# Will this change to a Trainium2 kernel pass its check?

The kernel runs 3 model parts in a row (pythia1b, helium, granmoe) on the 8 cores of one Trainium2 chip. It is written with Tile and Bass and kept as a source tree under src/, which a build step joins into one file. The check builds it, runs it in the instruction-level simulator with the race detector on, and compares the outputs with a reference. The source before the change passes.

## The change

~~~diff
--- a/src/granmoe/attend.py
+++ b/src/granmoe/attend.py
@@ -49,7 +49,7 @@
         k.release(bank, ready)
 def mix(k, bank):
     k.bank(bank)
-    k.hold(k.pe, k.values_made)
+    k.hold(k.pe, *k.values_made)
     out, p = k.a.f32(bank, P, 48), k.a["g_p"]
     for pair in range(PAIRS):
         for lane in range(LANES):
--- a/src/granmoe/prepare.py
+++ b/src/granmoe/prepare.py
@@ -34,13 +34,13 @@
     k.keys_repeated = k.done("pool", k.pool.tensor_copy(k.a["keys_t"][:, :, PAST:], k.a["keys_t"][:, :, : COLUMNS - PAST]))
 def clear_parts(k):
     k.parts_cleared = k.done("dve", k.dve.memset(k.a["recv_z"], 0.0))
-def sort_values(k, lanes):
-    k.hold(k.dve, k.loaded["v_stage"])
-    if LANES - 1 in lanes:
-        k.settle("dve", k.dve.memset(k.a["v_past"][64 : NEW + 1, LANES - 1, :], 0.0))
-    for lane in lanes:
-        source = k.a["v_stage"].rearrange("p b (l e) -> p l b e", l=LANES)[:, lane]
-        k.values_made = k.done("dve", k.dve.tensor_copy(k.a["v_past"][:ROWS, lane].rearrange("p (b e) -> p b e", b=SEQS), source))
+def clear_new_value(k):
+    k.value_cleared = k.settle("dve", k.dve.memset(k.a["v_past"][64 : NEW + 1, LANES - 1, :], 0.0))
+def sort_values(k, engine, lane):
+    on, copy = (k.dve, k.dve.tensor_copy) if engine == "dve" else (k.act, k.act.copy)
+    k.hold(on, k.loaded["v_stage"], k.value_cleared)
+    source = k.a["v_stage"].rearrange("p b (l e) -> p l b e", l=LANES)[:, lane]
+    return k.done(engine, copy(k.a["v_past"][:ROWS, lane].rearrange("p (b e) -> p b e", b=SEQS), source))
 def _turned(k, w, out):
     by_cos, by_sin = (k.a["f_tmp"][:, n, :].rearrange("p (d h e) -> p d h e", d=TILES, h=2) for n in range(2))
     k.hold(k.dve, k.now("dve"))
--- a/src/helium/body.py
+++ b/src/helium/body.py
@@ -3,12 +3,11 @@
 from src.granmoe import prepare
 from src.helium import down, gate_up, norm
 from src.pythia1b import finish
-SORT_AT = {4: (0, 1), 5: (2, 3)}
 def gate_and_up(k):
     k.act.preload_act_table_set("natural_log_exp_and_others")
     k.joined, k.squared = [None] * 7, [None, None]
     k.hold(k.act, arrival(k, "y"), sent(k, "part_b"))
-    k.h_in_ready += [norm.scale_input(k, d) for d in range(4, 16)]
+    k.h_in_ready += [norm.scale_input(k, d) for d in range(len(k.h_in_ready), 16)]
     for half in range(2):
         norm.squares(k, half)
     for f in range(7):
@@ -20,8 +19,7 @@
         gate_up.join(k, f, banks, gated, upped)
         if f == 1:
             k.piece_b = rows_from_tiles(k, "own_b", "piece_b", 6, "dve", k.folded_b)
-        if f in SORT_AT:
-            prepare.sort_values(k, SORT_AT[f])
+            prepare.clear_new_value(k)
     k.gate_up_done = k.now("pe")
 def down_first(k):
     prepare.clear_parts(k)
--- a/src/pythia1b/second.py
+++ b/src/pythia1b/second.py
@@ -14,11 +14,13 @@
         mlp.gelu(k, f, 0, f % 4, mlp.up(k, f, 0, f % 4))
     k.up_done = k.now("pe")
 def down_first_half(k):
+    k.h_in_ready = []
     for d in range(16):
         bank = d % 4
-        if d == 14:
+        if d in (13, 15):
             k.hold(k.dve, arrival(k, "y"))
-            k.h_in_ready = [norm.scale_input(k, n) for n in range(4)]
+            first = len(k.h_in_ready)
+            k.h_in_ready += [norm.scale_input(k, n) for n in range(first, first + 5)]
         mlp.keep_part(k, d, "send_a", bank, mlp.down(k, d, 0, bank))
     k.parts_a = (k.now("act"), k.now("dve"))
     k.down_a_done = k.now("pe")
--- a/src/schedule.py
+++ b/src/schedule.py
@@ -38,9 +38,9 @@
     projections = load.projections(k)
     k.stream.feed(projections[:1], k.loaded["x0"])
     k.stream.feed(projections[1:2], k.loaded["x1"])
-    k.stream.feed(projections[2:] + load.up(k))
+    k.stream.feed(projections[2:])
     vectors.load_rest(k)
-    k.stream.feed(load.out(k) + g_load.projections(k) + g_load.past(k, "k_past", "k_past"))
+    k.stream.feed(load.up(k) + load.out(k) + g_load.projections(k) + g_load.past(k, "k_past", "k_past"))
     prompt.front(k)
     prompt.projections(k)
     up = h_load.up_low(k) + h_load.up_high(k)
@@ -52,11 +52,12 @@
     exchange.scatter_parts(k, "part_b", "send_b", "recv_b", *k.parts_b)
     second.turn_keys(k)
     exchange.signal(k, "turned", k.keys_read)
+    k.stream.feed(up[1:2], arrival(k, "part_b"), exchange.sent(k, "part_b"))
     prepare.repeat_keys(k)
     k.folded_b = finish.fold(k, 1, "b", 4)
     exchange.gather(k, "y", exchange.flat(k.a["own_b"]), k.a["recv_y"], k.folded_b, arrival(k, "turned"))
     second.up_first_half(k)
-    k.stream.feed(up[1:] + h_load.down(k), arrival(k, "y"), exchange.sent(k, "y"), k.up_done)
+    k.stream.feed(up[2:] + h_load.down(k), arrival(k, "y"), exchange.sent(k, "y"), k.up_done)
     second.down_first_half(k)
     k.stream.feed(g_load.past(k, "v_past", "v_stage") + g_load.output(k), k.down_a_done)
     exchange.scatter_parts(k, "part_a", "send_a", "recv_a", *k.parts_a)
@@ -68,7 +69,9 @@
     exchange.gather(k, "x", k.a["send_x"], k.a["recv_x"], k.shared, k.parts_cleared)
     h_body.down_lane(k, 0)
     exchange.scatter_lane(k, "part_h0", "send_h", 0, "recv_h0", *k.parts_h, arrival(k, "gated"))
+    k.values_made = [prepare.sort_values(k, engine, lane) for engine, lane in (("dve", 0), ("dve", 1), ("act", 2))]
     h_body.down_lane(k, 1)
+    k.values_made.append(prepare.sort_values(k, "act", 3))
     exchange.scatter_lane(k, "part_h1", "send_h", 1, "recv_h1", *k.parts_h)
     k.piece_a = rows_from_tiles(k, "own_a", "piece_a", 3, "act", k.folded_a)
     exchange.to_root(k, [exchange.rows_job(k, "rows_a", "piece_a", "rows_a", k.piece_a)])
~~~

## Review

The diff moves weight feeds, scaled-input steps and value sorting in src/schedule.py and the files it calls. Starting from its hunks in src/schedule.py: what is the full order of steps, feeds and exchanges around them, and where are k.h_in_ready and k.values_made used or set there?

~~~text
$ cat -n src/schedule.py | sed -n '20,99p'
20	        section.finish("x w_v w_q w_k h_a h_m", k.up_done)
21	        section.finish("w_gate", k.gate_up_done)
22	        store.rows_landed(k, section, "rows_b", "rows_b")
23	        section.finish("rows_a", k.piece_a)
24	    store.prompt_rows(k, 1, "rows_b")
25	    with k.open("rows") as section:
26	        store.rows_landed(k, section, "rows_a", "rows_a")
27	    store.prompt_rows(k, 0, "rows_a")
28	    with k.open("final"):
29	        g_finish.fold(k, 1)
30	        exchange.all_sent(k)
31	    store.decoded(k)
32	    with k.open("last") as section:
33	        store.rows_landed(k, section, "rows_h", "rows_h")
34	    store.helium_rows(k)
35	def layer_one(k):
36	    vectors.load_gains(k)
37	    k.stream.feed(load.prompt(k))
38	    projections = load.projections(k)
39	    k.stream.feed(projections[:1], k.loaded["x0"])
40	    k.stream.feed(projections[1:2], k.loaded["x1"])
41	    k.stream.feed(projections[2:] + load.up(k))
42	    vectors.load_rest(k)
43	    k.stream.feed(load.out(k) + g_load.projections(k) + g_load.past(k, "k_past", "k_past"))
44	    prompt.front(k)
45	    prompt.projections(k)
46	    up = h_load.up_low(k) + h_load.up_high(k)
47	    k.stream.feed(h_load.gate(k) + up[:1], k.k_filled)
48	    prompt.attention_and_up(k)
49	    k.hold(k.pool, k.softmax_done)
50	    project.clear(k)
51	    prompt.down_second_half(k)
52	    exchange.scatter_parts(k, "part_b", "send_b", "recv_b", *k.parts_b)
53	    second.turn_keys(k)
54	    exchange.signal(k, "turned", k.keys_read)
55	    prepare.repeat_keys(k)
56	    k.folded_b = finish.fold(k, 1, "b", 4)
57	    exchange.gather(k, "y", exchange.flat(k.a["own_b"]), k.a["recv_y"], k.folded_b, arrival(k, "turned"))
58	    second.up_first_half(k)
59	    k.stream.feed(up[1:] + h_load.down(k), arrival(k, "y"), exchange.sent(k, "y"), k.up_done)
60	    second.down_first_half(k)
61	    k.stream.feed(g_load.past(k, "v_past", "v_stage") + g_load.output(k), k.down_a_done)
62	    exchange.scatter_parts(k, "part_a", "send_a", "recv_a", *k.parts_a)
63	def layer_two(k):
64	    h_body.gate_and_up(k)
65	    exchange.to_root(k, [exchange.rows_job(k, "rows_b", "piece_b", "rows_b", k.piece_b, arrival(k, "part_a"))])
66	    exchange.signal(k, "gated", k.gate_up_done)
67	    h_body.down_first(k)
68	    exchange.gather(k, "x", k.a["send_x"], k.a["recv_x"], k.shared, k.parts_cleared)
69	    h_body.down_lane(k, 0)
70	    exchange.scatter_lane(k, "part_h0", "send_h", 0, "recv_h0", *k.parts_h, arrival(k, "gated"))
71	    h_body.down_lane(k, 1)
72	    exchange.scatter_lane(k, "part_h1", "send_h", 1, "recv_h1", *k.parts_h)
73	    k.piece_a = rows_from_tiles(k, "own_a", "piece_a", 3, "act", k.folded_a)
74	    exchange.to_root(k, [exchange.rows_job(k, "rows_a", "piece_a", "rows_a", k.piece_a)])
75	def layer_three(k):
76	    g_body.decode(k)
77	    z = ("z", [(lambda rank: k.a["recv_z"][:, rank, :], k.a["g_part"])], (k.part_z,))
78	    exchange.to_root(k, [z, exchange.rows_job(k, "rows_h", "piece_h", "rows_h", k.piece_h)])
~~~

Lines 35 to 78 show the step order; k.values_made and k.h_in_ready are not used in them. Hazards: the early up[1:2] feed may overwrite live bytes; scaled inputs in down_first_half may do so too; v_past may overlap a live tile. From those names: where are the tiles placed, and who uses k.h_in_ready and k.values_made?

~~~text
$ grep -rnE 'v_past|v_stage|h_in|h_u|w_up|values_made|send_b|recv_b|keys_read|recv_y|up_low|up_high' src
src/main.py:14:        "pythia1b_w_up": COLUMNS, "pythia1b_b_up": VECTOR, "pythia1b_w_down": ROWS, "pythia1b_b_down": VECTOR,
src/main.py:15:        "helium_w_gate": COLUMNS, "helium_w_up": COLUMNS, "helium_w_down": ROWS,
src/main.py:17:        "granmoe_k_past": HEADS, "granmoe_v_past": HEADS,
src/schedule.py:46:    up = h_load.up_low(k) + h_load.up_high(k)
src/schedule.py:52:    exchange.scatter_parts(k, "part_b", "send_b", "recv_b", *k.parts_b)
src/schedule.py:54:    exchange.signal(k, "turned", k.keys_read)
src/schedule.py:57:    exchange.gather(k, "y", exchange.flat(k.a["own_b"]), k.a["recv_y"], k.folded_b, arrival(k, "turned"))
src/schedule.py:61:    k.stream.feed(g_load.past(k, "v_past", "v_stage") + g_load.output(k), k.down_a_done)
src/pythia1b/mlp.py:8:    w = by_tile(k.a["w_up"], LANES)
src/pythia1b/mlp.py:12:        k.hold(k.pe, k.loaded[f"w_up{d // 4}"], k.h_m_ready[d])
src/pythia1b/plan.py:10:    ("w_up", "w2", 0, (P, 2, 8192), BF16, "front", "up"),
src/pythia1b/plan.py:23:    ("send_b", "act", 21504, (P, TILES, HALF), BF16, "down_b", "fold"),
src/pythia1b/plan.py:24:    ("recv_b", "act", 27648, (P, 8, 2 * HALF), BF16, "down_b", "fold"),
src/pythia1b/plan.py:30:    ("recv_y", "act", 39936, (P, 8, 2 * HALF), BF16, "down_b", "decode"),
src/pythia1b/prompt.py:71:        mlp.keep_part(k, d, "send_b", bank, mlp.down(k, d, 1, bank))
src/pythia1b/load.py:13:    w = rows_by_block(k.ins["pythia1b_w_up"], 2, LANES)
src/pythia1b/load.py:15:    return [(f"w_up{i}", k.a["w_up"][:, block, cols], w[:, block, cols]) for i, (block, cols) in enumerate(parts)]
src/pythia1b/second.py:21:            k.h_in_ready = [norm.scale_input(k, n) for n in range(4)]
src/granmoe/project.py:14:    tiles = k.a["recv_y"].rearrange("p i (j t) -> p i j t", j=2)[:, 0:4, :, 168:192]
src/granmoe/plan.py:7:    ("v_stage", "w3", 28672, (ROWS, SEQS, LANES * HEAD), BF16, "gate_up", "gate_up"),
src/granmoe/plan.py:8:    ("v_past", "w3", 16384, (NEW + 1, LANES, SEQS * HEAD), BF16, "gate_up", "decode"),
src/granmoe/prepare.py:25:    k.keys_read = k.done("pe", last)
src/granmoe/prepare.py:26:    return k.keys_read
src/granmoe/prepare.py:38:    k.hold(k.dve, k.loaded["v_stage"])
src/granmoe/prepare.py:40:        k.settle("dve", k.dve.memset(k.a["v_past"][64 : NEW + 1, LANES - 1, :], 0.0))
src/granmoe/prepare.py:42:        source = k.a["v_stage"].rearrange("p b (l e) -> p l b e", l=LANES)[:, lane]
src/granmoe/prepare.py:43:        k.values_made = k.done("dve", k.dve.tensor_copy(k.a["v_past"][:ROWS, lane].rearrange("p (b e) -> p b e", b=SEQS), source))
src/granmoe/attend.py:52:    k.hold(k.pe, k.values_made)
src/granmoe/attend.py:57:            v, weights = k.a["v_past"][:rows, lane, P * pair : P * (pair + 1)], p[:rows, lane, 4 * pair : 4 * pair + 4]
src/helium/body.py:11:    k.h_in_ready += [norm.scale_input(k, d) for d in range(4, 16)]
src/helium/body.py:16:        gated, upped = gate_up.product(k, "w_gate", f, banks[0]), gate_up.product(k, "h_up", f, banks[1])
src/helium/norm.py:8:    y, gain = k.a["recv_y"][:, i, j * HALF : (j + 1) * HALF], k.a["gains"][:, GAIN_H + d : GAIN_H + d + 1]
src/helium/norm.py:9:    return k.done("dve", k.dve.tensor_scalar(k.a["h_in"][:, d, :], y, gain, None, ALU.mult))
src/helium/norm.py:12:    y = k.a["recv_y"][:, cores, :].rearrange("p r (j t) -> p r j t", j=2)
src/helium/plan.py:6:    ("h_up_lo", "w1", 28160, (P, 5, 2 * HIDDEN), BF16, "attend", "gate_up"),
src/helium/plan.py:7:    ("h_up_hi", "w1", 49152, (P, 3, 2 * HIDDEN), BF16, "down_a", "gate_up"),
src/helium/plan.py:10:    ("h_in", "act", 27648, (P, TILES, HALF), BF16, "gate_up", "gate_up"),
src/helium/load.py:11:def up_low(k):
src/helium/load.py:12:    return _blocks(k, "w_up", "h_up_lo", 0, 2, 3)
src/helium/load.py:13:def up_high(k):
(45 lines in all)
~~~

The grep put v_past at w3 16384, v_stage at w3 28672, h_in and recv_b both at act 27648, recv_y at act 39936 and h_up_hi at w1 49152, with a k.h_in_ready list. Following src/pythia1b/plan.py: which tiles lie on those bytes and during which sections?

~~~text
$ cat -n src/pythia1b/plan.py | sed -n '1,70p'
1	from src.common.arena import BF16, F32
2	from src.common.shapes import HALF, OWN, P, T, TILES
3	BUFFERS = [
4	    ("x", "w1", 0, (P, 3, 2048), BF16, "front", "front"),
5	    ("w_v", "w1", 12288, (P, 2, 2048), BF16, "front", "qk"),
6	    ("w_q", "w1", 20480, (P, 2, 2048), BF16, "front", "qk"),
7	    ("w_k", "w1", 28672, (P, 2, 2048), BF16, "front", "qk"),
8	    ("h_a", "w1", 36864, (P, TILES, T), BF16, "front", "qk"),
9	    ("h_m", "w1", 49152, (P, TILES, T), BF16, "front", "up"),
10	    ("w_up", "w2", 0, (P, 2, 8192), BF16, "front", "up"),
11	    ("w_o", "w3", 0, (P, 2, 2048), BF16, "front", "down_a"),
12	    ("w_down", "w3", 8192, (P, 8, 2048), BF16, "front", "down_a"),
13	    ("hid", "act", 0, (P, 8, T), BF16, "attend", "down_a"),
14	    ("q_t", "act", 6144, (P, 2, T), BF16, "qk", "attend"),
15	    ("k_t", "act", 7680, (P, 2, T), BF16, "qk", "attend"),
16	    ("junk", "act", 12288, (P, 2048), BF16, "front", "front"),
17	    ("v_r", "act", 13824, (P, 3, OWN), BF16, "qk", "attend"),
18	    ("probs", "act", 11520, (P, 3, T), BF16, "attend", "attend"),
19	    ("probs_t", "act", 9216, (P, 3, T), BF16, "attend", "attend"),
20	    ("mix_t", "act", 15360, (P, 2, T), BF16, "attend", "down_a"),
21	    ("rope_tab", "act", 16896, (64, 2, T), BF16, "front", "attend"),
22	    ("rope_tmp", "act", 18432, (64, 2, T), F32, "qk", "attend"),
23	    ("send_b", "act", 21504, (P, TILES, HALF), BF16, "down_b", "fold"),
24	    ("recv_b", "act", 27648, (P, 8, 2 * HALF), BF16, "down_b", "fold"),
25	    ("send_a", "act", 6144, (P, TILES, HALF), BF16, "down_a", "gate_up"),
26	    ("recv_a", "act", 33792, (P, 8, 2 * HALF), BF16, "down_b", "gate_up"),
27	    ("own_b", "act", 12288, (P, 2, HALF), BF16, "fold", "hdown"),
28	    ("own_a", "act", 13440, (P, 2, HALF), BF16, "fold", "gate_up"),
29	    ("fold_tmp", "act", 20480, (P, HALF), F32, "fold", "gate_up"),
30	    ("recv_y", "act", 39936, (P, 8, 2 * HALF), BF16, "down_b", "decode"),
31	    ("piece_b", "act", 16896, (96, 2, OWN), BF16, "fold", "gate_up"),
32	    ("piece_a", "act", 17920, (96, 2, OWN), BF16, "fold", "gate_up"),
33	    ("x_own", "act", 66176, (96, 4, OWN), BF16, "front", "gate_up"),
34	    ("rows_b", "w3", 0, (96, 2, 2048), BF16, "fold", "gate_up"),
35	    ("rows_a", "w3", 8192, (96, 2, 2048), BF16, "fold", "gate_up"),
36	    ("gains", "const", 0, (P, 88), F32, "front", "final"),
37	    ("rows_ln", "const", 4096, (8, 1024), BF16, "front", "front"),
38	    ("rows_rms", "const", 6144, (12, OWN), BF16, "front", "front"),
39	    ("bias_raw", "const", 864, (P, 20), BF16, "front", "final"),
40	    ("bias", "const", 928, (P, 20), F32, "front", "final"),
41	    ("stats", "const", 1024, (P, 2, 4, 6), F32, "front", "front"),
42	    ("moments", "const", 1312, (P, 2, 2), F32, "front", "front"),
43	    ("norm_scale", "const", 1344, (P, 3), F32, "front", "front"),
44	    ("act_sums", "const", 1376, (P, 4), F32, "front", "front"),
45	    ("row_max", "const", 1408, (P, 3, 2), F32, "front", "attend"),
46	    ("row_sum", "const", 1440, (P, 3, 2), F32, "front", "attend"),
47	    ("trig_raw", "const", 1472, (P, 3, 2, 32), BF16, "front", "front"),
48	]
49	GAIN_A, BIAS_A, GAIN_M, BIAS_M, GAIN_H, GAIN_G = 0, 16, 32, 48, 64, 80
50	B_Q, B_K, B_V, B_UP, B_O, B_DOWN, B_OUT = 0, 2, 4, 6, 14, 16, 18
~~~

The grep also listed src/helium/plan.py and src/granmoe/plan.py as placing tiles, in the same row form as src/pythia1b/plan.py. Following those names: what are the complete rows placed in regions w1, w2, w3, act and any others across src, and which sections do they name?

~~~text
$ grep -rnE '^ +\("[a-z_0-9]+", "[a-z0-9]+", [0-9]+, |^[A-Z_, ]+ = ' src
src/main.py:8:ALL = ("core_a", "core_b", "hbm")
src/main.py:9:COLUMNS, ROWS, VECTOR, HEADS = (None, ALL), (ALL, None), (ALL,), (None, ALL, None, None)
src/common/kit.py:4:ALU = mybir.AluOpType
src/common/kit.py:5:ACT = mybir.ActivationFunctionType
src/common/arena.py:5:WIDTH = {BF16: 2, F32: 4}
src/common/arena.py:6:PHASES = ("front", "qk", "attend", "up", "down_b", "down_a", "fold", "gate_up", "hdown", "decode", "final")
src/common/arena.py:7:ZONES = {"const": (0, 7168), "w1": (7168, 61440), "w2": (68608, 32768), "w3": (101376, 40960), "act": (142336, 70400)}
src/common/arena.py:8:TOTAL = 212736
src/common/arena.py:9:BANKS = 8
src/common/stream.py:2:SLOTS = 8
src/common/order.py:2:ENGINES = ("pe", "act", "dve", "pool", "sp")
src/common/consts.py:4:EPS = 1e-6
src/common/consts.py:5:EPS_LN = 1e-5
src/common/consts.py:6:MASKED = -(2.0**100)
src/common/consts.py:7:OPS = mybir.AluOpType
src/common/consts.py:8:BUFFERS = [
src/common/consts.py:9:    ("ident", "const", 1856, (P, P), BF16, "front", "final"),
src/common/consts.py:10:    ("ones", "const", 2112, (P, P), BF16, "front", "final"),
src/common/consts.py:11:    ("causal", "const", 2368, (P, P), BF16, "front", "final"),
src/common/consts.py:12:    ("turn", "const", 2624, (64, 64), BF16, "front", "final"),
src/common/consts.py:13:    ("eps", "const", 2752, (P, 1), F32, "front", "final"),
src/common/consts.py:14:    ("eps_ln", "const", 2784, (P, 1), F32, "front", "final"),
src/common/exchange.py:5:NODE_CORES, ALL_ENGINES = 128, 16
src/common/shapes.py:1:P = 128
src/common/shapes.py:2:CORES = 8
src/common/shapes.py:3:GROUP = [list(range(CORES))]
src/common/shapes.py:4:T = 384
src/common/shapes.py:5:HALF = 192
src/common/shapes.py:6:D = 2048
src/common/shapes.py:7:TILES = 16
src/common/shapes.py:8:OWN = 256
src/pythia1b/norm.py:3:COLUMNS = 2048
src/pythia1b/config.py:1:HEADS = 8
src/pythia1b/config.py:2:HEAD = 256
src/pythia1b/config.py:3:TURNED = 32
src/pythia1b/config.py:4:SCORE_SCALE = 0.0625
src/pythia1b/config.py:5:HIDDEN = 1024
src/pythia1b/config.py:6:HID_TILES = 8
src/pythia1b/config.py:7:ROWS = 3
src/pythia1b/config.py:8:LANES = 8
(155 lines in all)
~~~

Row listing was cut before the helium and granmoe tiles; src/pythia1b/plan.py lines 3 to 47 gave the pythia1b tiles, h_m at w1 49152 until up, recv_b until fold. From v_stage, whose row ends in gate_up: what lies at w3 28672 in later phases in src/granmoe/plan.py?

~~~text
$ cat -n src/granmoe/plan.py | sed -n '1,50p'
1	from src.common.arena import BF16, F32
2	from src.common.shapes import P
3	from src.granmoe.config import COLUMNS, HEAD, LANES, NEW, PADDED, PAIRS, ROWS, SEQS, TILES
4	SMALL = 8192
5	BUFFERS = [
6	    ("k_past", "act", 36864, (ROWS, SEQS, LANES * HEAD), BF16, "front", "up"),
7	    ("v_stage", "w3", 28672, (ROWS, SEQS, LANES * HEAD), BF16, "gate_up", "gate_up"),
8	    ("v_past", "w3", 16384, (NEW + 1, LANES, SEQS * HEAD), BF16, "gate_up", "decode"),
9	    ("g_wq", "act", 49152, (P, TILES, 2 * HEAD), BF16, "front", "attend"),
10	    ("g_wk", "act", 51200, (P, TILES, HEAD), BF16, "front", "attend"),
11	    ("g_wv", "act", 52224, (P, TILES, HEAD), BF16, "front", "attend"),
12	    ("f_tmp", "act", 53248, (P, 2, TILES * HEAD), F32, "front", "attend"),
13	    ("g_wo", "w2", 28672, (P, 2, 1024), BF16, "gate_up", "final"),
14	    ("keys_t", "act", 49152, (P, PAIRS, COLUMNS), BF16, "up", "decode"),
15	    ("f_q", "act", 57984, (P, TILES, 2, 2 * HEAD), BF16, "front", "decode"),
16	    ("f_k", "act", 62080, (P, TILES, 2 * HEAD), BF16, "front", "decode"),
17	    ("f_v", "act", 64128, (P, TILES, 2 * HEAD), BF16, "front", "decode"),
18	    ("recv_z", "w1", 45056, (P, 8, 256), BF16, "hdown", "final"),
19	    ("g_trig", "const", 3264, (P, 2, 32), BF16, "front", "final"),
20	    ("parity", "const", 2816, (P, PAIRS, 2, 2), F32, "front", "final"),
21	    ("pick_new", "const", 3008, (NEW + 1, P), BF16, "front", "final"),
22	    ("g_x", "const", 3392, (P, TILES, PADDED), BF16, "up", "decode"),
23	    ("g_sq", "w1", SMALL + 512, (P, TILES, SEQS), BF16, "hdown", "decode"),
24	    ("g_root", "w1", SMALL + 896, (P, SEQS), F32, "hdown", "decode"),
25	    ("g_mask", "w1", SMALL + 992, (P, PAIRS, 2, 2), F32, "hdown", "decode"),
26	    ("g_q", "w1", SMALL + 1184, (P, PAIRS, 2, 2), BF16, "hdown", "decode"),
27	    ("g_ktmp", "w1", SMALL + 1280, (P, PAIRS, 2), F32, "hdown", "decode"),
28	    ("g_v", "w1", SMALL + 1376, (P, SEQS), F32, "hdown", "decode"),
29	    ("g_top", "w1", SMALL + 1472, (P, 2, 48), F32, "hdown", "decode"),
30	    ("g_diff", "w1", SMALL + 1856, (P, LANES, 48), F32, "hdown", "decode"),
31	    ("g_p", "w1", SMALL + 2624, (P, LANES, 48), BF16, "hdown", "decode"),
32	    ("g_tmp", "w1", SMALL + 3008, (P, 3, 48), F32, "hdown", "decode"),
33	    ("g_mix", "const", 3904, (P, 16, 2, 2), BF16, "up", "decode"),
34	    ("g_part", "w1", SMALL + 3584, (P, 256), BF16, "hdown", "decode"),
35	    ("g_rows", "w1", SMALL + 4096, (P, 256), F32, "hdown", "final"),
36	    ("g_out", "w1", SMALL + 5120, (P, 256), BF16, "hdown", "final"),
37	]
~~~

The same listing left src/helium/plan.py open, where lines 6, 7 and 10 place h_up_lo, h_up_hi and h_in. From those names and from sort_values moving into the hdown part of src/schedule.py: which helium tiles share bytes with v_stage, v_past, recv_b or h_m?

~~~text
$ cat -n src/helium/plan.py | sed -n '1,40p'
1	from src.common.arena import BF16, F32
2	from src.common.shapes import HALF, OWN, P, TILES
3	from src.helium.config import HIDDEN
4	BUFFERS = [
5	    ("w_gate", "w1", 0, (P, 8, 2 * HIDDEN), BF16, "attend", "gate_up"),
6	    ("h_up_lo", "w1", 28160, (P, 5, 2 * HIDDEN), BF16, "attend", "gate_up"),
7	    ("h_up_hi", "w1", 49152, (P, 3, 2 * HIDDEN), BF16, "down_a", "gate_up"),
8	    ("h_down", "w2", 0, (P, 7, 2048), BF16, "down_a", "hdown"),
9	    ("h_sq", "act", 21504, (P, 8, 2, HALF), BF16, "gate_up", "gate_up"),
10	    ("h_in", "act", 27648, (P, TILES, HALF), BF16, "gate_up", "gate_up"),
11	    ("h_hid", "act", 0, (P, 7, HALF), BF16, "gate_up", "hdown"),
12	    ("h_root", "act", 2688, (P, HALF), F32, "gate_up", "gate_up"),
13	    ("h_tmp0", "act", 3456, (P, 2, HALF), F32, "gate_up", "gate_up"),
14	    ("h_tmp1", "act", 68224, (P, 2, HALF), F32, "gate_up", "gate_up"),
15	    ("send_h", "act", 21504, (P, TILES, HALF), BF16, "hdown", "decode"),
16	    ("send_x", "act", 69760, (P, 192), BF16, "hdown", "decode"),
17	    ("recv_h0", "act", 27648, (P, 8, HALF), BF16, "hdown", "decode"),
18	    ("recv_h1", "act", 30720, (P, 8, HALF), BF16, "hdown", "decode"),
19	    ("recv_x", "act", 46080, (P, 8, 192), BF16, "hdown", "decode"),
20	    ("own_h", "act", 6144, (P, 2, HALF), BF16, "hdown", "decode"),
21	    ("piece_h", "act", 6912, (96, 2, OWN), BF16, "hdown", "decode"),
22	    ("rows_h", "w1", 0, (96, 2, 2048), BF16, "hdown", "final"),
23	]
~~~

The tile rows name phases, while src/schedule.py lines 20 to 28 finish tiles by section. From k.stream.feed in the diff and src/common/stream.py in the listing: how does a feed wait, how many slots can it hold, and how are loads ordered?

~~~text
$ cat -n src/common/stream.py | sed -n '1,60p'
1	from src.common.order import Count
2	SLOTS = 8
3	class Stream:
4	    def __init__(self, k):
5	        self.k, self.next = k, 0
6	        self.slots = [Count(k, f"stream_{n}", step=16) for n in range(SLOTS)]
7	    def load(self, name, out, in_, *after):
8	        k, slot = self.k, self.slots[self.next % SLOTS]
9	        self.next += 1
10	        for mark in after:
11	            k.hold(k.sp, mark)
12	        if slot.value:
13	            k.hold(k.sp, slot.now())
14	        k.loaded[name] = slot.mark(k.sp.dma_start(out=out, in_=in_))
15	        return k.loaded[name]
16	    def marks(self, name):
17	        return [mark for part, mark in self.k.loaded.items() if part.rstrip("0123456789") == name]
18	    def feed(self, loads, *after):
19	        for name, out, in_ in loads:
20	            self.load(name, out, in_, *after)
~~~

Plans show v_stage ending in gate_up, and no w3 row of granmoe or helium lies there later; h_in shares act 27648 with recv_b. Feed order is slot by slot on sp, each load held on its marks. Following scale_input from src/helium/body.py line 11: what does it wait for before writing h_in and reading recv_y and gains?

~~~text
$ cat -n src/helium/norm.py | sed -n '1,45p'
1	from src.common.kit import ACT, ALU
2	from src.common.norms import inverse_root
3	from src.common.shapes import CORES, HALF, P
4	from src.helium.config import WIDTH
5	from src.pythia1b.plan import GAIN_H
6	def scale_input(k, d):
7	    i, j = divmod(d, 2)
8	    y, gain = k.a["recv_y"][:, i, j * HALF : (j + 1) * HALF], k.a["gains"][:, GAIN_H + d : GAIN_H + d + 1]
9	    return k.done("dve", k.dve.tensor_scalar(k.a["h_in"][:, d, :], y, gain, None, ALU.mult))
10	def squares(k, half):
11	    cores = slice(4 * half, 4 * half + 4)
12	    y = k.a["recv_y"][:, cores, :].rearrange("p r (j t) -> p r j t", j=2)
13	    sq = k.a["h_sq"][:, cores]
14	    k.hold(k.dve, k.done("act", k.act.activation(sq, y, ACT.Square)))
15	    k.squared[half] = k.done("dve", k.dve.tensor_tensor(sq[:, :, 0, :], sq[:, :, 0, :], sq[:, :, 1, :], ALU.add))
16	def root(k, bank):
17	    k.bank(bank)
18	    out = k.a.f32(bank, P, HALF)
19	    for r in range(CORES):
20	        k.hold(k.pe, k.squared[r // 4])
21	        last = k.pe.matmul(out, k.a["ones"], k.a["h_sq"][:, r, 0, :], start=r == 0, stop=r == CORES - 1)
22	    k.hold(k.act, k.done("pe", last))
23	    k.root_ready = inverse_root(k, k.a["h_root"], out, WIDTH, k.a["eps"])
24	    k.release(bank, k.root_ready)
~~~

Open too is how the phases named in the tile rows act on addresses, since sort_values moves past gate_up while reading v_stage. From PHASES and ZONES in the listing of src/common/arena.py: what frees a tile or checks its use?

~~~text
$ cat -n src/common/arena.py | sed -n '1,70p'
1	import math
2	from contextlib import contextmanager
3	from concourse import mybir
4	BF16, F32 = mybir.dt.bfloat16, mybir.dt.float32
5	WIDTH = {BF16: 2, F32: 4}
6	PHASES = ("front", "qk", "attend", "up", "down_b", "down_a", "fold", "gate_up", "hdown", "decode", "final")
7	ZONES = {"const": (0, 7168), "w1": (7168, 61440), "w2": (68608, 32768), "w3": (101376, 40960), "act": (142336, 70400)}
8	TOTAL = 212736
9	BANKS = 8
10	class Buffer:
11	    def __init__(self, name, zone, offset, shape, dtype, first, last):
12	        self.name, self.shape, self.dtype = name, shape, dtype
13	        self.bytes = math.prod(shape[1:]) * WIDTH[dtype]
14	        self.start = ZONES[zone][0] + offset
15	        self.span = range(PHASES.index(first), PHASES.index(last) + 1)
16	        assert offset % 32 == 0 and offset + self.bytes <= ZONES[zone][1], f"{name}: does not fit its zone"
17	    def clashes(self, other):
18	        bytes_meet = self.start < other.start + other.bytes and other.start < self.start + self.bytes
19	        return bytes_meet and self.span.start < other.span.stop and other.span.start < self.span.stop
20	class Arena:
21	    def __init__(self, nc, base, banks, plans):
22	        self.nc, self.base, self.bank = nc, base, banks
23	        self.buffers = {}
24	        for plan in plans:
25	            for row in plan:
26	                new = Buffer(*row)
27	                assert new.name not in self.buffers, f"{new.name}: placed twice"
28	                for old in self.buffers.values():
29	                    assert not new.clashes(old), f"{new.name} and {old.name} share bytes in one phase"
30	                self.buffers[new.name] = new
31	        self.tensors, self.touched = {}, set()
32	    def __getitem__(self, name):
33	        self.touched.add(name)
34	        return self.whole(name)
35	    def whole(self, name):
36	        if name.startswith("bank"):
37	            return self.bank[int(name[4:])][:, :]
38	        if name not in self.tensors:
39	            b = self.buffers[name]
40	            self.tensors[name] = self.nc.alloc_sbuf_tensor_at(name, list(b.shape), b.dtype, offset=self.base + b.start)
41	        return self.tensors[name][tuple(slice(None) for _ in self.buffers[name].shape)]
42	    def f32(self, bank, parts, *dims):
43	        self.touched.add(f"bank{bank}")
44	        flat = self.bank[bank][:parts, : math.prod(dims)]
45	        return _shaped(flat, dims)
46	    def bf16(self, bank, parts, *dims):
47	        self.touched.add(f"bank{bank}")
48	        n = math.prod(dims)
49	        flat = self.bank[bank][:parts, : (n + 1) // 2].bitcast(BF16)
50	        return _shaped(flat[:, :n], dims)
51	def _shaped(flat, dims):
52	    if len(dims) == 1:
53	        return flat
54	    names = "abcd"[: len(dims)]
55	    pattern = f"p ({' '.join(names)}) -> p {' '.join(names)}"
56	    return flat.rearrange(pattern, **dict(zip(names[1:], dims[1:])))
57	@contextmanager
58	def open_arena(nc, plans):
59	    from contextlib import ExitStack
60	    with ExitStack() as stack:
61	        base = -(-nc.sbuf_base // 32) * 32
62	        stack.enter_context(nc.sbuf_tensor("arena_slab", [128, TOTAL // 4], F32))
63	        banks = [stack.enter_context(nc.psum_tensor(f"bank{b}", [128, 512], F32)) for b in range(BANKS)]
64	        yield Arena(nc, base, banks, plans)
~~~

Norm line 9 writes h_in with no wait of its own, so the one in src/pythia1b/second.py is the guard; arena lines 17 to 41 fix addresses and check phase names, not actual times. From up[1:2] in the diff and src/helium/load.py lines 11 to 13 in the grep: which blocks does up[1] fill, h_up_lo or h_up_hi over h_m?

~~~text
$ cat -n src/helium/load.py | sed -n '1,30p'
1	from src.common.shapes import rows_by_block
2	from src.helium.config import HID_TILES, tile_rows
3	def _blocks(k, source, to, first, *counts):
4	    w, loads, at = rows_by_block(k.ins["helium_" + source], 8), [], 0
5	    for n, count in enumerate(counts):
6	        loads.append((f"{to}{n}", k.a[to][:, at : at + count, :], w[:, first + at : first + at + count, :]))
7	        at += count
8	    return loads
9	def gate(k):
10	    return _blocks(k, "w_gate", "w_gate", 0, 2, 2, 2, 2)
11	def up_low(k):
12	    return _blocks(k, "w_up", "h_up_lo", 0, 2, 3)
13	def up_high(k):
14	    return _blocks(k, "w_up", "h_up_hi", 5, 3)
15	def down(k):
16	    w, last = k.ins["helium_w_down"], HID_TILES - 1
17	    parts = [(f"h_down{n}", k.a["h_down"][:, 3 * n : 3 * n + 3, :], w[384 * n : 384 * n + 384, :].rearrange("(f p) d -> p f d", p=128)) for n in range(2)]
18	    return [*parts, ("h_down2", k.a["h_down"][: tile_rows(last), last, :], w[768:880, :])]
~~~

Lines 11 and 12 put up[1] in blocks 2 to 4 of h_up_lo; h_up_hi is up[2], still held on k.up_done, so h_m is untouched. From arrival and exchange.sent in the added feed: which semaphores count them, are these shared by part_b and y, and which engine sends?

~~~text
$ cat -n src/common/exchange.py | sed -n '1,80p'
1	from concourse.libnrt import PhysicalAddress
2	from concourse.replica_groups import get_dma_mask_from_physical, logical_to_physical_core_id
3	from src.common.order import Mark
4	from src.common.shapes import CORES, OWN
5	NODE_CORES, ALL_ENGINES = 128, 16
6	class Port:
7	    def __init__(self, k, name):
8	        self.arrived, self.sent = (k.tc.alloc_semaphore(f"{kind}_{name}") for kind in ("arrived", "sent"))
9	        self.total, self.own = 0, k.pool.remote_dma_broadcast_local_sem_inc
10	def _open(k, name, after):
11	    port = k.ports[name] = Port(k, name)
12	    k.hold(k.pool, *after)
13	    return port
14	def _send(k, name, out, in_, after, **pattern):
15	    port = _open(k, name, after)
16	    inst = k.pool.remote_dma_broadcast_einops(out, in_, port.arrived, port.sent, **pattern)
17	    port.total = inst.ins.remote_sem_inc()
18	def to_root(k, jobs):
19	    ports = [Port(k, name) for name, _, _ in jobs]
20	    for arm in k.pool.switch_core_id(n=NODE_CORES):
21	        rank = arm.logical % CORES
22	        root = PhysicalAddress.from_phys(logical_to_physical_core_id(arm.logical - rank))
23	        mask = get_dma_mask_from_physical(arm.pa.phys, root.phys)
24	        for port, (_, transfers, after) in zip(ports, jobs):
25	            for mark in after:
26	                k.pool.wait_ge(mark.sem, mark.value)
27	            for to, source in transfers:
28	                k.pool.remote_dma(to(rank), source, port.arrived, port.sent, root.pnc, root.rid, mask)
29	            if rank:
30	                k.pool.sem_inc(port.arrived, sum(_engines(r) for r in range(CORES)) * len(transfers))
31	            if _engines(rank) < ALL_ENGINES:
32	                k.pool.sem_inc(port.sent, (ALL_ENGINES - _engines(rank)) * len(transfers))
33	        assert mask.bit_count() == _engines(rank)
34	    for port, (name, transfers, _) in zip(ports, jobs):
35	        port.total, port.own = sum(_engines(r) for r in range(CORES)) * len(transfers), ALL_ENGINES * len(transfers)
36	        k.ports[name] = port
37	def all_sent(k):
38	    for name in k.ports:
39	        k.hold(k.pool, sent(k, name))
40	def _engines(rank):
41	    return ALL_ENGINES if rank < CORES // 2 else 8
42	def arrival(k, name):
43	    return Mark(k.ports[name].arrived, k.ports[name].total, None)
44	def sent(k, name):
45	    return Mark(k.ports[name].sent, k.ports[name].own, None)
46	def signal(k, name, *after):
47	    port = _open(k, name, after)
48	    inst = k.pool.remote_sem_update_broadcast(port.arrived, port.sent)
49	    port.total = inst.ins.remote_sem_inc()
50	def flat(ap):
51	    return ap.rearrange("p a b -> p (a b)")
52	def scatter_parts(k, name, send, recv, *after):
53	    _send(k, name, k.a[recv], flat(k.a[send]), after, rearrange="R p (S f) -> S p R f")
54	def scatter_lane(k, name, send, lane, recv, *after):
55	    tiles = k.a[send].rearrange("p (i j) t -> p j i t", j=2)[:, lane]
56	    _send(k, name, k.a[recv], tiles, after, rearrange="R p S t -> S p R t")
57	def gather(k, name, mine, every, *after):
58	    _send(k, name, every, mine, after, repeat="R p f -> S p R f")
59	def rows_job(k, name, piece, rows, *after):
60	    def half(n):
61	        return lambda rank: k.a[rows][:, n, rank * OWN : (rank + 1) * OWN]
62	    return name, [(half(n), k.a[piece][:, n, :]) for n in range(2)], after
~~~

Each port has its own arrived and sent semaphore (lines 8 and 11), and pool sends, so part_b and y counts cannot mix. Following k.settle, k.done, k.hold from the diff and touched from the arena: does settle return a usable mark, does hold take several, and does a section check v_stage against its phase?

~~~text
$ grep -rnE 'touched|\.open\(|def (open|hold|settle|done|now|mark)|return (Mark|self\.|mark|last)|for mark in|wait_ge|self\.(hold|done|now)\(|\.span|then_inc|layer_(one|two|three)\(|^(LANES|ROWS|NEW|SEQS|HEAD|NEW)\b.*=' src
src/schedule.py:12:    with k.open("constants", ends=("pool",)):
src/schedule.py:15:    with k.open("stack") as section:
src/schedule.py:16:        layer_one(k)
src/schedule.py:17:        layer_two(k)
src/schedule.py:18:        layer_three(k)
src/schedule.py:25:    with k.open("rows") as section:
src/schedule.py:28:    with k.open("final"):
src/schedule.py:32:    with k.open("last") as section:
src/schedule.py:35:def layer_one(k):
src/schedule.py:63:def layer_two(k):
src/schedule.py:75:def layer_three(k):
src/common/kit.py:19:    def open(self, name, ends=("pe", "act", "dve")):
src/common/kit.py:21:    def hold(self, engine, *marks):
src/common/kit.py:23:    def done(self, engine, inst):
src/common/kit.py:24:        return self.counts[engine].mark(inst)
src/common/kit.py:25:    def settle(self, engine, inst):
src/common/kit.py:26:        mark = self.done(engine, inst)
src/common/kit.py:27:        self.hold(getattr(self, engine), mark)
src/common/kit.py:28:        return mark
src/common/kit.py:29:    def now(self, engine):
src/common/kit.py:30:        return self.counts[engine].now()
src/common/kit.py:32:        self.hold(self.pe, *self.banks[number].free)
src/common/arena.py:15:        self.span = range(PHASES.index(first), PHASES.index(last) + 1)
src/common/arena.py:19:        return bytes_meet and self.span.start < other.span.stop and other.span.start < self.span.stop
src/common/arena.py:31:        self.tensors, self.touched = {}, set()
src/common/arena.py:33:        self.touched.add(name)
src/common/arena.py:34:        return self.whole(name)
src/common/arena.py:37:            return self.bank[int(name[4:])][:, :]
src/common/arena.py:41:        return self.tensors[name][tuple(slice(None) for _ in self.buffers[name].shape)]
src/common/arena.py:43:        self.touched.add(f"bank{bank}")
src/common/arena.py:47:        self.touched.add(f"bank{bank}")
src/common/arena.py:58:def open_arena(nc, plans):
src/common/stream.py:10:        for mark in after:
src/common/stream.py:16:    def marks(self, name):
src/common/order.py:10:    def mark(self, inst):
src/common/order.py:11:        inst.then_inc(self.sem, self.step)
src/common/order.py:13:        return self.now()
src/common/order.py:14:    def now(self):
src/common/order.py:15:        return Mark(self.sem, self.value, self.k.section.name)
src/common/order.py:33:        k.a.touched.clear()
(61 lines in all)
~~~

The grep showed that settle returns its mark (src/common/kit.py line 28), that hold takes several marks (line 21), and that the three layers share section stack (src/schedule.py lines 15 to 18). It did not show a phase check on v_stage outside clashes. Unread and open: the body of order.py, src/helium/gate_up.py, vectors.load_rest. Does the changed kernel pass the check?

## Verdict

1. The change loads h_up_lo blocks 2 to 4 earlier, delays w_up's load, scales ten h_in tiles early, and sorts values on dve and act after down_lane 0 and 1.
2. Early load: src/helium/load.py line 12 keeps up[1] at w1 28160 + 2*3520 to 45760 if HIDDEN is 880 (likely), below h_m at 49152. Its older bytes, w_k and h_a, end in phase qk; the part_b marks follow. h_up_hi keeps k.up_done.
3. Counts: Port (exchange.py line 8) allocates per name, so part_b and y cannot mix. Pool sends; scatter_parts precedes the sp wait, so no cycle is seen.
4. h_in lies on recv_b (27648). norm.py line 9 has no wait; the dve hold on arrival y at d 13 precedes it, and gather y holds k.folded_b. Counts 5 + 5, then 10 to 15, fill all 16 in order.
5. v_past's memset lost the v_stage wait, which implied k.down_a_done for w_down's bytes. At f 1 it follows gate_up.join on dve, likely waiting for pe products issued after down. This weighs most; gate_up.py is unread.
6. settle returns its mark, so act copies follow the memset; attend's pe holds all four copies. v_stage's bytes have no later w3 tenant, and one section covers the layers.
7. The w_up reorder keeps its loaded marks (mlp.py line 12); load_rest is unread. Likely passes.

Forecast: passes.

## The check

~~~text
tile_stack_pythia1b_helium_granmoe.py: 41 modules, 1432 lines
Relative error of output 0 in the simulator: 4.123e-03
Relative error of output 1 in the simulator: 4.886e-03
Relative error of output 2 in the simulator: 4.886e-03
1 passed
~~~

## What the pass rests on

The check passed with 1 passed and errors up to 4.886e-03; it does not show which guard mattered. The early h_in writes rest on the arrival y wait in src/pythia1b/second.py, as src/helium/norm.py line 9 has none. Is that wait on one line that stands once here, with other dve waits ahead of it?

~~~text
$ cat -n src/pythia1b/second.py | sed -n '1,40p'
1	from src.common.exchange import arrival
2	from src.granmoe import prepare
3	from src.helium import norm
4	from src.pythia1b import mlp
5	from src.pythia1b.config import HID_TILES
6	KEY_BANKS = (4, 5, 6, 7)
7	def turn_keys(k):
8	    k.hold(k.dve, k.now("dve"))
9	    transposed = [prepare.transpose_keys(k, group, bank) for group, bank in enumerate(KEY_BANKS)]
10	    for group, bank in enumerate(KEY_BANKS):
11	        prepare.keep_keys(k, group, bank, transposed[group])
12	def up_first_half(k):
13	    for f in range(HID_TILES):
14	        mlp.gelu(k, f, 0, f % 4, mlp.up(k, f, 0, f % 4))
15	    k.up_done = k.now("pe")
16	def down_first_half(k):
17	    k.h_in_ready = []
18	    for d in range(16):
19	        bank = d % 4
20	        if d in (13, 15):
21	            k.hold(k.dve, arrival(k, "y"))
22	            first = len(k.h_in_ready)
23	            k.h_in_ready += [norm.scale_input(k, n) for n in range(first, first + 5)]
24	        mlp.keep_part(k, d, "send_a", bank, mlp.down(k, d, 0, bank))
25	    k.parts_a = (k.now("act"), k.now("dve"))
26	    k.down_a_done = k.now("pe")
~~~

Line 21 is the single hold on the arrival of y in this file; line 8 holds dve earlier on its own count, and the loop names no other wait for y. Does the check report the reads of recv_y by the early scale_input steps when that line is gone?

The hold of dve on arrival y at src/pythia1b/second.py line 21 guards the ten scale_input steps at d 13 and 15. Each reads recv_y, which the eight cores fill by remote DMA in gather y, and writes h_in over recv_b. src/helium/norm.py line 9 adds no wait. Without line 21 nothing read so far orders dve behind those incoming writes, as the arrival hold of act in src/helium/body.py comes later; the race detector should report the DMA write of recv_y against the dve read.

~~~diff
--- a/src/pythia1b/second.py
+++ b/src/pythia1b/second.py
@@ -18,7 +18,6 @@
     for d in range(16):
         bank = d % 4
         if d in (13, 15):
-            k.hold(k.dve, arrival(k, "y"))
             first = len(k.h_in_ready)
             k.h_in_ready += [norm.scale_input(k, n) for n in range(first, first + 5)]
         mlp.keep_part(k, d, "send_a", bank, mlp.down(k, d, 0, bank))
~~~

The check should fail with a RaceCondition from the race detector, between the remote DMA write of recv_y and the dve tensor_scalar of scale_input at src/helium/norm.py line 9; an uninitialized read of recv_y is the less likely form.

~~~text
tile_stack_pythia1b_helium_granmoe.py: 41 modules, 1431 lines
E   concourse.bass_interp.WorkerFailure: Worker process crashed during simulation: 8 (exit code 1)
E   Worker 8 raised RuntimeError: Attempt to read data for sbuf tensor timed_kernel/recv_y_1282 (id: 66) accessed memory that's potentially conflicting with
E     - timed_kernel/k_past_193 (debug: Some(OpDebugInfo(OpDebugInfoData { op_name: None, tensorizer_id: None, filename: Some("tile_stack_pythia1b_helium_granmoe.py"), lineno: Some(43), bass_funcname: Some("common_arena__Arena.whole"), kernel_name: Some("test_tile_stack_pythia1b_helium_granmoe:timed_kernel"), 
E    [len(self.mem_ids) = 105]
E   caused by RuntimeError: in instruction I-1617: OpDebugInfo(OpDebugInfoData { op_name: None, tensorizer_id: None, filename: Some("tile_stack_pythia1b_helium_granmoe.py"), lineno: Some(1114), bass_funcname: Some("helium_norm__scale_input"), kernel_name: Some("test_tile_stack_pythia1b_helium_granmoe:timed_kernel"), 
1 failed
~~~

## Why

In src/pythia1b/second.py, line 21 holds dve on the arrival of y before scale_input reads recv_y; src/helium/norm.py line 9 adds no wait. With that line the changed kernel passed. Without it worker 8 stopped in scale_input, because its read of recv_y met bytes of k_past, which shares part of that memory (act 36864 and 39936). The runs do not isolate the early h_up_lo load, the v_past memset or the value copies on act. The verdict was right, but the try's forecast slipped on the form: it put a RaceCondition first, while the check that a read finds bytes last written through its own tensor spoke. In these runs the scale_input steps in down_first_half held with the dve wait on the arrival of y ahead of them, and failed without it.

Read before the verdict: src/schedule.py:20-99, src/pythia1b/plan.py:1-70, src/granmoe/plan.py:1-50, src/helium/plan.py:1-40, src/common/stream.py:1-60, src/helium/norm.py:1-45, src/common/arena.py:1-70, src/helium/load.py:1-30, src/common/exchange.py:1-80.
